# Will this change to a Trainium2 kernel pass its check?

The kernel runs 3 model parts in a row (falcon3, mt5d, qwen306) on the 8 cores of one Trainium2 chip. It is written with Tile and Bass and kept as a source tree under src/, which a build step joins into one file. The check builds it, runs it in the instruction-level simulator with the race detector on, and compares the outputs with a reference. The source before the change passes.

## The change

~~~diff
--- a/src/common/softmax.py
+++ b/src/common/softmax.py
@@ -7,14 +7,15 @@
 def exps(k, out, rows, m, scale, total, after):
     k.A.wait(after)
     return k.A.up(k.act.activation(out, rows, ACT.Exp, bias=m, scale=scale, accum_out=total))
-def divide(k, rows, total, after, other=None, line=None):
+def inverse(k, total, after, other=None):
     k.V.wait(after)
     if other is not None:
         k.V.wait(k.V.up(k.dve.tensor_tensor(total, total, other, ALU.add)))
-    inverse = k.V.up(k.dve.reciprocal(total, total))
+    return k.V.up(k.dve.reciprocal(total, total))
+def divide(k, rows, inverses, after, line=None):
+    line = line or k.V
+    line.wait(after)
     if line is k.A:
-        k.A.wait(inverse)
-        return k.A.up(k.act.activation(rows, rows, ACT.Copy, scale=total))
-    k.V.wait(inverse)
-    return k.V.up(k.dve.tensor_scalar(rows, rows, total, None, ALU.mult))
+        return k.A.up(k.act.activation(rows, rows, ACT.Copy, scale=inverses))
+    return k.V.up(k.dve.tensor_scalar(rows, rows, inverses, None, ALU.mult))
 
--- a/src/falcon3/down.py
+++ b/src/falcon3/down.py
@@ -30,6 +30,9 @@
             mm = matmul(k, i, j)
         p.tile_in[i] = k.P.up(mm)
         move(k, i, k.bank[i % 4], p.tile_in[i])
-def send(k, i):
-    k.x.scatter(k.f.part_in[i][:], k.f.part[i][:], "R p S f -> S p R f")
+def send(k):
+    k.x.scatter(k.f.part_in[0][:], k.f.part[0][:], "R p S f -> S p R f")
+def send_rest(k, lo, hi):
+    cols = slice(32 * (lo - MT5), 32 * (hi - MT5))
+    k.x.scatter(k.f.part_in[1][:, :, cols], k.f.part[1][:, :, cols], "R p S f -> S p R f")
 
--- a/src/mt5d/attention.py
+++ b/src/mt5d/attention.py
@@ -14,7 +14,7 @@
 def exps(k, g, full):
     p = k.m
     rows = k.bank[3 + g][:, 0:192]
-    m, r = p.small[:, 2 * g:2 * g + 1], p.small[:, 2 * g + 1:2 * g + 2]
+    m, r = p.small[:, g:g + 1], p.small[:, 3 + g:4 + g]
     k.V.wait(full)
     ready = softmax.shift(k, m, SCALE, k.V.up(k.dve.reduce_max(m, rows, X)))
     return softmax.exps(k, p.p[g][:], rows, m, SCALE, r, ready)
@@ -24,7 +24,7 @@
     k.P.wait(rows)
     for u in range(2):
         full = k.pe.transpose(b[0:96, 128 * u:128 * u + 128], p.p[g][:, 96 * u:96 * u + 96], k.c.ident[:])
-    line, copy = (k.V, k.dve.tensor_copy) if g == 1 else (k.A, k.act.copy)
+    line, copy = (k.A, k.act.copy) if g == 1 else (k.V, k.dve.tensor_copy)
     line.wait(k.P.up(full))
     return line.up(copy(p.pT[g][:], b[0:96, 0:256].rearrange("p (u n) -> p u n", u=2)))
 def run(k):
@@ -33,7 +33,8 @@
     full = [scores(k, g) for g in range(3)]
     done = [exps(k, g, full[g]) for g in range(3)]
     qkv.turn_v(k)
-    rows = [softmax.divide(k, p.p[g][:], p.small[:, 2 * g + 1:2 * g + 2], done[g]) for g in range(3)]
+    total = softmax.inverse(k, p.small[:, 3:6], done[2])
+    rows = [softmax.divide(k, p.p[g][:], p.small[:, 3 + g:4 + g], total, k.A if g == 1 else None) for g in range(3)]
     turns = [turned(k, g, rows[g]) for g in range(3)]
     b = k.bank[7]
     k.P.wait(p.v_in)
--- a/src/mt5d/cross.py
+++ b/src/mt5d/cross.py
@@ -5,50 +5,48 @@
 from src.mt5d.config import GROUPS, SCALE
 def scores(k, g):
     p = k.m
-    b = (k.bank[2 * g], k.bank[2 * g + 1])
     k.P.wait(p.qk_in)
     for head, token, n, row in GROUPS[g]:
         half = slice(64 * head, 64 * head + 64)
-        for u, lo, hi in ((0, 0, 512), (1, 512, 640)):
-            mm = k.pe.matmul(b[u][row:row + n, 0:hi - lo], p.qk[half, 0, token:token + n], p.ck[half, lo:hi], start=True, stop=True)
+        for bank, lo, hi in ((g, 0, 512), (3 + g, 512, 640)):
+            mm = k.pe.matmul(k.bank[bank][row:row + n, 0:hi - lo], p.qk[half, 0, token:token + n], p.ck[half, lo:hi], start=True, stop=True)
     return k.P.up(mm)
 def exps(k, g, full):
     p = k.m
-    b = (k.bank[2 * g], k.bank[2 * g + 1])
-    m, r, m2, r2 = (p.small[:, 4 * g + i:4 * g + i + 1] for i in range(4))
+    b = (k.bank[g], k.bank[3 + g][:, 0:128])
+    m, m2, r, r2 = (p.small[:, 3 * i + g:3 * i + g + 1] for i in range(4))
     k.V.wait(full)
     k.dve.reduce_max(m, b[0][:], X)
-    ready = softmax.shift(k, m, SCALE, k.V.up(k.dve.reduce_max(m2, b[1][:, 0:128], X)), m2)
+    ready = softmax.shift(k, m, SCALE, k.V.up(k.dve.reduce_max(m2, b[1], X)), m2)
     softmax.exps(k, p.cp[g][:, 0:512], b[0][:], m, SCALE, r, ready)
-    return softmax.exps(k, p.cp[g][:, 512:640], b[1][:, 0:128], m, SCALE, r2, ready)
-def turned(k, g, rows, free):
+    return softmax.exps(k, p.cp[g][:, 512:640], b[1], m, SCALE, r2, ready)
+def turned(k, g, rows):
     p = k.m
-    b = k.bank[6 + g % 2].bitcast(BF16)
-    k.P.wait(rows, free)
+    b = k.bank[g].bitcast(BF16)
+    k.P.wait(rows)
     for t in range(5):
         full = k.pe.transpose(b[:, 128 * t:128 * t + 128], p.cp[g][:, 128 * t:128 * t + 128], k.c.ident[:])
-    k.V.wait(k.P.up(full))
-    return k.V.up(k.dve.tensor_copy(p.cpT[g][:], b[:, 0:640].rearrange("p (t n) -> p t n", t=5)))
+    line, copy = (k.A, k.act.copy) if g == 1 else (k.V, k.dve.tensor_copy)
+    line.wait(k.P.up(full))
+    return line.up(copy(p.cpT[g][:], b[:, 0:640].rearrange("p (t n) -> p t n", t=5)))
 def run(k):
     p = k.m
     k.P.wait(*p.w_in["wcq"])
     p.qk_in = qkv.factored(k, p.qk[:, 0:1, :], k.bank[6], 1, qkv.product(k, p.wcq, k.bank[6]))
     full = [scores(k, g) for g in range(3)]
-    exp = [exps(k, g, full[g]) for g in range(3)]
-    memory.values(k, (6, 7), k.A, k.act.copy)
-    rows = [softmax.divide(k, p.cp[g][:], p.small[:, 4 * g + 1:4 * g + 2], exp[g], p.small[:, 4 * g + 3:4 * g + 4], k.A if g == 1 else None)
-            for g in range(3)]
-    turns = []
-    for g in range(3):
-        turns.append(turned(k, g, rows[g], turns[0] if g == 2 else p.cv_in))
-    b = k.bank[0]
-    k.P.wait(exp[0], p.cv_in)
+    done = [exps(k, g, full[g]) for g in range(3)]
+    memory.values(k, (6, 7), k.V, k.dve.tensor_copy)
+    total = softmax.inverse(k, p.small[:, 6:9], done[2], p.small[:, 9:12])
+    rows = [softmax.divide(k, p.cp[g][:], p.small[:, 6 + g:7 + g], total, k.A if g == 1 else None) for g in range(3)]
+    turns = [turned(k, g, rows[g]) for g in range(3)]
+    b = k.bank[3]
+    k.P.wait(p.cv_in)
     for g in range(3):
         k.P.wait(turns[g])
         for head, token, n, row in GROUPS[g]:
             for t in range(5):
                 mm = k.pe.matmul(b[64 * head:64 * head + 64, token:token + n], p.cv[:, t, 64 * head:64 * head + 64],
                                  p.cpT[g][:, t, row:row + n], start=t == 0, stop=t == 4, skip_group_check=True)
-    k.A.wait(k.P.up(mm))
-    p.mix_in = k.A.up(k.act.copy(p.mix[:], b[:, 0:192]))
+    k.V.wait(k.P.up(mm))
+    p.mix_in = k.V.up(k.dve.tensor_copy(p.mix[:], b[:, 0:192]))
 
--- a/src/mt5d/out.py
+++ b/src/mt5d/out.py
@@ -10,14 +10,14 @@
         for i in range(2):
             mm = k.pe.matmul(b[:, 192 * i:192 * i + 192], w[:, pairs(2 * u + i)], p.mix[:], start=i == 0, stop=True, skip_group_check=True)
         full = k.P.up(mm)
-        out = p.part[:, :, 2 * u:2 * u + 2, :]
-        src = b[:, 0:384].rearrange("p (i s n) -> p s i n", i=2, s=8)
-        if u == 1:
-            k.A.wait(full)
-            k.A.up(k.act.activation(out, src, ACT.Copy, scale=flag))
-        else:
-            k.V.wait(full)
-            k.V.up(k.dve.tensor_scalar(out, src, flag, None, ALU.mult))
+        for i in range(2):
+            out, src = p.part[:, :, 2 * u + i, :], b[:, 192 * i:192 * i + 192].rearrange("p (s n) -> p s n", s=8)
+            if u == 0 or u == 2 and i == 0:
+                k.V.wait(full)
+                free = k.V.up(k.dve.tensor_scalar(out, src, flag, None, ALU.mult))
+            else:
+                k.A.wait(full, free if u == 2 else None)
+                k.A.up(k.act.activation(out, src, ACT.Copy, scale=flag))
 def send(k):
     k.x.scatter(k.m.part_in[:], k.m.part[:].rearrange("p s i n -> p s (i n)"), "R p S f -> S p R f")
 def take(k, bank, x):
--- a/src/qwen306/attention.py
+++ b/src/qwen306/attention.py
@@ -29,7 +29,7 @@
     ready = softmax.shift(k, m, SCALE, k.V.up(k.dve.reduce_max(m, b[:], X)), m2)
     softmax.exps(k, p.p[:, 0:512], b[:], m, SCALE, r, ready)
     exps = softmax.exps(k, p.p[:, 512:528], p.s2[:], m, SCALE, r2, ready)
-    return softmax.divide(k, p.p[:], r, exps, r2)
+    return softmax.divide(k, p.p[:], r, softmax.inverse(k, r, exps, r2))
 def mixed(k, done):
     p, c = k.q, k.c
     b = k.bank[0].bitcast(BF16)
--- a/src/qwen306/plan.py
+++ b/src/qwen306/plan.py
@@ -6,7 +6,7 @@
         B = a.region("B1")
         self.v_past = B.take("q_v_past", [128, 16, 4, 128], BF16, (F_FFN2 + 1, Q_ATT))
         self.k_rows = B.take("q_k_rows", [128, 16, 4, 128], BF16, (F_FFN2 + 1, Q_QKV))
-        self.kT = a.region("C", 16).take("q_kT", [128, 16, 512], BF16, (M_FFN, Q_ATT))
+        self.kT = a.region("A", 24).take("q_kT", [128, 16, 512], BF16, (M_CO, Q_ATT))
         C = a.region("C")
         self.gate, self.up = (C.take("q_" + n, [128, 8, 384], BF16, (M_FFN, Q_FFN)) for n in ("gate", "up"))
         self.sum1 = a.region("X").take("q_sum1", [128, 8, 128], BF16, (M_CO, Q_OUT))
--- a/src/schedule.py
+++ b/src/schedule.py
@@ -64,7 +64,7 @@
         ffn.finish(k, lambda: tables(k, SILU))
         down.first(k)
         down.product(k, (4, 5))
-    down.send(k, 0)
+    down.send(k)
 def mt5d(k):
     p = k.m
     with Section(k):
@@ -98,42 +98,43 @@
     with Section(k):
         out.take(k, 4, k.f.y0T[:, 0:6, 0:24])
         p.norm.begin(p.x[:], "mt5d_g_c", p.x_in, p.h)
+        down.product(k, (12,))
         q_attention.zeros(k)
     qkv.send(k)
     with Section(k):
         p.norm.factors(k.bank[5])
         memory.keys(k, (1, 2))
     qkv.send_factors(k)
+    down.send_rest(k, 6, 12)
     with Section(k):
         k.w.hold_sent(p.h)
         q_load.keys(k, 0, 8)
         q_load.front(k, "qk")
-        down.product(k, (12, 13))
     with Section(k):
         cross.run(k)
-        out.parts(k, "wco", (1, 2, 3))
+        out.parts(k, "wco", (4, 5, 6))
     out.send(k)
     with Section(k):
         k.w.hold_sent(p.part)
         q_load.front(k, "v")
         q_load.values(k, 0, 1)
-        down.product(k, (14, 15))
-        k.turner.run(k, 2, (5, 6, 7))
-    down.send(k, 1)
+        down.product(k, (13,))
+        k.turner.run(k, 5, (5, 6, 7))
     with Section(k):
         out.take(k, 5, p.x[:])
         p.norm.begin(p.x[:], "mt5d_g_m", p.x_in, p.h)
+        down.product(k, (14,))
     qkv.send(k)
     with Section(k):
-        p.norm.factors(k.bank[2])
+        p.norm.factors(k.bank[1])
         tables(k, GELU)
-        k.turner.run(k, 2, (4, 6, 7))
+        down.product(k, (15,))
     qkv.send_factors(k)
+    down.send_rest(k, 12, 16)
     with Section(k):
         k.w.hold_sent(p.h)
         q_load.values(k, 1, 6)
-        k.turner.run(k, 4, (5, 6, 7))
-        reduce.add_up(k, 1, 4, k.V)
+        k.turner.run(k, 6, (5, 6, 7))
     with Section(k):
         m_ffn.run(k)
     m_ffn.send_next(k)
@@ -146,11 +147,9 @@
         q_load.values(k, 6, 8)
         q_load.rest(k)
         warm(k, 5, 2)
-        k.turner.run(k, 8, (0, 1, 2, 3))
-        reduce.rows(k, (5, 6))
-    reduce.send(k)
+        k.turner.run(k, 5, (0, 1, 2, 3))
+        reduce.add_up(k, 1, 7, k.V)
     k.is_first = k.sp_rank == 0
-    reduce.store(k)
     with Section(k):
         q_qkv.take_x(k, 4)
         warm(k, 7, 4)
@@ -164,8 +163,10 @@
     q_ffn.send(k, p.sum1, p.part[0])
     with Section(k):
         m_reduce.run(k, (3, 4))
-        warm(k, 7, 4)
+        reduce.rows(k, (0, 1))
     m_reduce.send(k)
+    reduce.send(k)
+    reduce.store(k)
     with Section(k):
         p.x_in = q_ffn.total(k, p.sum1, 5, p.x, p.x0)
         p.norm.begin(p.x[:], "qwen306_g_m", p.x_in, p.h)
@@ -192,7 +193,7 @@
     q.norm = Columns(k, q_config.TILES, q_config.SEQ, q_config.DIM, q.sq, q.r)
     k.turner = cache.Turner(k)
     into = (*f.mix_all, *f.x1_all, f.ssq_all, f.x1_own, *f.part_in, m.h_all, m.r_all, m.part_in, m.next_in, q.sum1, q.sum2)
-    k.x = Exchange(k, 22, [t[:] for t in into] + [t[:, :] for t in (k.y0_all, k.y1_all)])
+    k.x = Exchange(k, 23, [t[:] for t in into] + [t[:, :] for t in (k.y0_all, k.y1_all)])
     with tc.manual_schedule():
         falcon3(k)
         mt5d(k)
~~~

## Review

The diff joins the softmax totals of three groups into one reciprocal over p.small[:, 3:6] and p.small[:, 6:9], and moves q_kT to region A at 24. Where are small, GROUPS, kT and the region calls set, and with what shapes and lifetimes?

~~~text
$ grep -rnE 'GROUPS|small|region\(|kT\b|memset|\.take\("' src
src/qwen306/plan.py:6:        B = a.region("B1")
src/qwen306/plan.py:7:        self.v_past = B.take("q_v_past", [128, 16, 4, 128], BF16, (F_FFN2 + 1, Q_ATT))
src/qwen306/plan.py:8:        self.k_rows = B.take("q_k_rows", [128, 16, 4, 128], BF16, (F_FFN2 + 1, Q_QKV))
src/qwen306/plan.py:9:        self.kT = a.region("C", 16).take("q_kT", [128, 16, 512], BF16, (M_FFN, Q_ATT))
src/qwen306/plan.py:10:        C = a.region("C")
src/qwen306/plan.py:11:        self.gate, self.up = (C.take("q_" + n, [128, 8, 384], BF16, (M_FFN, Q_FFN)) for n in ("gate", "up"))
src/qwen306/plan.py:12:        self.sum1 = a.region("X").take("q_sum1", [128, 8, 128], BF16, (M_CO, Q_OUT))
src/qwen306/plan.py:13:        self.sum2 = a.region("B0", 29.5).take("q_sum2", [128, 8, 128], BF16, (M_CO, Q_OUT))
src/qwen306/plan.py:14:        A = a.region("A")
src/qwen306/plan.py:16:        self.wq = A.take("q_wq", [128, 8, 256], BF16, late)
src/qwen306/plan.py:17:        self.wk = A.take("q_wk", [128, 8, 128], BF16, late)
src/qwen306/plan.py:18:        self.wv = A.take("q_wv", [128, 8, 128], BF16, late)
src/qwen306/plan.py:19:        self.wo = A.take("q_wo", [128, 2, 1024], BF16, late)
src/qwen306/plan.py:20:        self.down = A.take("q_down", [128, 3, 1024], BF16, late)
src/qwen306/plan.py:21:        E = a.region("E", 0, 8)
src/qwen306/plan.py:23:        self.qpad = E.take("q_qpad", [128, 16, 32], BF16, live)
src/qwen306/plan.py:24:        self.qrow = E.take("q_qrow", [128, 4, 32], BF16, live)
src/qwen306/plan.py:25:        self.x = E.take("q_x", [128, 8, 16], F32, live)
src/qwen306/plan.py:26:        self.x0 = E.take("q_x0", [128, 8, 16], BF16, live)
src/qwen306/plan.py:27:        self.h = E.take("q_h", [128, 8, 16], BF16, live)
src/qwen306/plan.py:28:        self.sq = E.take("q_sq", [128, 8, 16], BF16, live)
src/qwen306/plan.py:29:        self.r = E.take("q_r", [128, 16], F32, live)
src/qwen306/plan.py:30:        self.col = E.take("q_col", [16, 1], F32, live)
src/qwen306/plan.py:31:        self.u, self.usq, self.ur, self.t = (E.take("q_" + n, [128, 48], F32, live) for n in ("u", "usq", "ur", "t"))
src/qwen306/plan.py:32:        self.q = E.take("q_q", [128, 16, 2], BF16, live)
src/qwen306/plan.py:33:        self.k = E.take("q_k", [128, 16], BF16, live)
src/qwen306/plan.py:34:        self.v = E.take("q_v", [16, 128], BF16, live)
src/qwen306/plan.py:35:        self.s2 = E.take("q_s2", [128, 16], F32, live)
src/qwen306/plan.py:36:        self.small = E.take("q_small", [128, 8], F32, live)
src/qwen306/plan.py:37:        self.p = E.take("q_p", [128, 528], BF16, live)
src/qwen306/plan.py:38:        self.pT = E.take("q_pT", [128, 5, 32], BF16, live)
src/qwen306/plan.py:39:        self.mix = E.take("q_mix", [128, 2, 16], BF16, live)
src/qwen306/plan.py:41:        self.g = E.take("q_g", [128, 2, 48], F32, live)
src/qwen306/plan.py:42:        self.act = E.take("q_act", [128, 48], F32, live)
src/qwen306/plan.py:43:        self.hid = E.take("q_hid", [128, 3, 16], BF16, live)
src/qwen306/plan.py:44:        S = a.region("S", 13, 5)
src/qwen306/plan.py:45:        self.y2T = S.take("q_y2T", [128, 8, 16], BF16, (Q_FFN, Q_OUT))
src/qwen306/plan.py:46:        self.y2r = S.take("q_y2r", [16, 1024], BF16, (Q_FFN, Q_OUT))
src/qwen306/attention.py:7:    k.pool.memset(p.qrow[:], 0.0)
src/qwen306/attention.py:8:    k.pool.memset(p.sum2[:], 0.0)
(139 lines in all)
~~~

The last result was cut at 40 of 139 lines: src/qwen306/plan.py:9 shows kT at region C offset 16 from M_FFN, but GROUPS and the mt5d tile small were not among them. Which rows does GROUPS give each group, how is mt5d small placed and written, and which regions hold mt5d tiles?

~~~text
$ grep -rnE 'GROUPS *=|small|region\(|HEADS|memset|\.take\("' src/mt5d
src/mt5d/cross.py:18:    m, r, m2, r2 = (p.small[:, 4 * g + i:4 * g + i + 1] for i in range(4))
src/mt5d/cross.py:39:    rows = [softmax.divide(k, p.cp[g][:], p.small[:, 4 * g + 1:4 * g + 2], exp[g], p.small[:, 4 * g + 3:4 * g + 4], k.A if g == 1 else None)
src/mt5d/config.py:7:GROUPS = (((0, 0, 128, 0),), ((0, 128, 64, 0), (1, 0, 64, 64)), ((1, 64, 128, 0),))
src/mt5d/plan.py:6:        A = a.region("A", 24, 15)
src/mt5d/plan.py:7:        self.mem = A.take("m_mem", [128, 5, 768], BF16, (F_DOWN, M_CROSS))
src/mt5d/plan.py:8:        self.memT = A.take("m_memT", [128, 6, 640], BF16, (F_DOWN, M_CROSS))
src/mt5d/plan.py:9:        D = a.region("D")
src/mt5d/plan.py:11:            setattr(self, n, D.take("m_" + n, [128, 6, 128], BF16, (F_FRONT, M_CROSS)))
src/mt5d/plan.py:13:            setattr(self, n, D.take("m_" + n, [128, 768], BF16, (F_FRONT, M_CO)))
src/mt5d/plan.py:14:        self.ck = D.take("m_ck", [128, 640], BF16, (F_FRONT, M_CROSS))
src/mt5d/plan.py:15:        self.cv = D.take("m_cv", [128, 5, 128], BF16, (F_FRONT, M_CROSS))
src/mt5d/plan.py:16:        B = a.region("B0")
src/mt5d/plan.py:17:        self.gate = B.take("m_gate", [128, 6, 256], BF16, (F_FFN2, M_FFN))
src/mt5d/plan.py:18:        self.up = B.take("m_up", [128, 6, 256], BF16, (F_FFN2, M_FFN))
src/mt5d/plan.py:19:        self.down = B.take("m_down", [128, 2, 768], BF16, (F_FFN2, M_FFN))
src/mt5d/plan.py:20:        self.h_all = B.take("m_h_all", [128, 8, 144], BF16, (M_QKV, M_FFN))
src/mt5d/plan.py:21:        self.r_all = B.take("m_r_all", [128, 8, 24], F32, (M_QKV, M_FFN))
src/mt5d/plan.py:22:        self.part_in = B.take("m_part_in", [128, 8, 144], BF16, (M_SELF, Q_ATT))
src/mt5d/plan.py:23:        self.next_in = B.take("m_next_in", [128, 8, 96], BF16, (M_FFN, Q_QKV))
src/mt5d/plan.py:24:        self.part = B.take("m_part", [128, 8, 6, 24], BF16, (M_SELF, Q_ATT))
src/mt5d/plan.py:25:        self.next = B.take("m_next", [128, 6, 16], BF16, (M_FFN, Q_ATT))
src/mt5d/plan.py:26:        self.hid = B.take("m_hid", [128, 2, 192], BF16, (M_FFN, M_FFN))
src/mt5d/plan.py:29:        self.y1T = B.take("m_y1T", [128, 6, 24], BF16, (M_OUT, Q_ATT))
src/mt5d/plan.py:30:        self.y1r = B.take("m_y1r", [24, 768], BF16, (M_OUT, Q_ATT))
src/mt5d/plan.py:31:        S = a.region("S", 4, 4)
src/mt5d/plan.py:33:        self.x = S.take("m_x", [128, 6, 24], F32, live)
src/mt5d/plan.py:34:        self.h = S.take("m_h", [128, 6, 24], BF16, live)
src/mt5d/plan.py:35:        self.sq = S.take("m_sq", [128, 6, 24], BF16, live)
src/mt5d/plan.py:36:        self.r = S.take("m_r", [128, 24], F32, live)
src/mt5d/plan.py:37:        self.small = S.take("m_small", [128, 16], F32, live)
src/mt5d/plan.py:38:        self.qk = S.take("m_qk", [128, 2, 192], BF16, live)
src/mt5d/plan.py:39:        self.mix = S.take("m_mix", [128, 192], BF16, live)
src/mt5d/plan.py:40:        S = a.region("S", 13, 8)
src/mt5d/plan.py:41:        self.vT = S.take("m_vT", [128, 192], BF16, (M_QKV, M_SELF))
src/mt5d/plan.py:42:        self.v = S.take("m_v", [96, 2, 128], BF16, (M_QKV, M_SELF))
src/mt5d/plan.py:46:        S = a.region("S", 13, 8)
src/mt5d/attention.py:17:    m, r = p.small[:, 2 * g:2 * g + 1], p.small[:, 2 * g + 1:2 * g + 2]
src/mt5d/attention.py:36:    rows = [softmax.divide(k, p.p[g][:], p.small[:, 2 * g + 1:2 * g + 2], done[g]) for g in range(3)]
~~~

src/mt5d/config.py:7 gives every group rows 0 to 128, and src/mt5d/plan.py:6-8 puts mem and memT at region A offset 24 until M_CROSS, beneath the new kT. How does region place tiles and check lifetimes, in which order stand the phases, and what falcon3 tiles use region A?

~~~text
$ grep -rnE 'def region|class Arena|M_CROSS|M_CO\b|Q_ATT *=|region\("A"|def take|"A":|"C":|A=|class Turner|class Exchange|class Section|part_in|y[01]_all' src
src/schedule.py:194:    into = (*f.mix_all, *f.x1_all, f.ssq_all, f.x1_own, *f.part_in, m.h_all, m.r_all, m.part_in, m.next_in, q.sum1, q.sum2)
src/schedule.py:195:    k.x = Exchange(k, 22, [t[:] for t in into] + [t[:, :] for t in (k.y0_all, k.y1_all)])
src/qwen306/plan.py:2:from src.common.stages import F_FFN2, M_CO, M_FFN, M_SELF, Q_ATT, Q_FFN, Q_OUT, Q_QKV
src/qwen306/plan.py:12:        self.sum1 = a.region("X").take("q_sum1", [128, 8, 128], BF16, (M_CO, Q_OUT))
src/qwen306/plan.py:13:        self.sum2 = a.region("B0", 29.5).take("q_sum2", [128, 8, 128], BF16, (M_CO, Q_OUT))
src/qwen306/plan.py:14:        A = a.region("A")
src/qwen306/plan.py:22:        live = (M_CO, Q_OUT)
src/qwen306/cache.py:2:class Turner:
src/qwen306/qkv.py:4:def take_x(k, bank):
src/common/stages.py:2:M_QKV, M_SELF, M_MID, M_CROSS, M_CO, M_FFN, M_OUT = range(8, 15)
src/common/arena.py:3:REGIONS = {"K": 7, "A": 48, "B0": 32, "B1": 32, "C": 32, "D": 15, "E": 18, "S": 21, "X": 2.5}
src/common/arena.py:11:class Arena:
src/common/arena.py:29:    def region(self, name, at=0.0, size=None):
src/common/arena.py:38:    def take(self, name, shape, dtype, live):
src/common/lines.py:44:class Section:
src/common/exchange.py:10:class Exchange:
src/common/kernel.py:23:        self.y0_all = nc.dram_tensor("y0_all", [256, 2048], BF16)
src/common/kernel.py:24:        self.y1_all = nc.dram_tensor("y1_all", [192, 768], BF16)
src/mt5d/reduce.py:7:    k.V.wait(added(k, b, lambda s: p.part_in[:, s, :], 144))
src/mt5d/reduce.py:17:    k.x.to_first(k.y1_all[:, :], lambda r: k.y1_all[24 * r:24 * r + 24, :], k.m.y1r[:])
src/mt5d/reduce.py:19:    k.sp.dma_start(out=k.outs[1][:, :], in_=k.y1_all[:, :], cond=k.is_first)
src/mt5d/plan.py:2:from src.common.stages import F_DOWN, F_DOWN2, F_FFN2, F_FRONT, M_CO, M_CROSS, M_FFN, M_OUT, M_QKV, M_SELF, Q_ATT, Q_QKV
src/mt5d/plan.py:6:        A = a.region("A", 24, 15)
src/mt5d/plan.py:7:        self.mem = A.take("m_mem", [128, 5, 768], BF16, (F_DOWN, M_CROSS))
src/mt5d/plan.py:8:        self.memT = A.take("m_memT", [128, 6, 640], BF16, (F_DOWN, M_CROSS))
src/mt5d/plan.py:11:            setattr(self, n, D.take("m_" + n, [128, 6, 128], BF16, (F_FRONT, M_CROSS)))
src/mt5d/plan.py:13:            setattr(self, n, D.take("m_" + n, [128, 768], BF16, (F_FRONT, M_CO)))
src/mt5d/plan.py:14:        self.ck = D.take("m_ck", [128, 640], BF16, (F_FRONT, M_CROSS))
src/mt5d/plan.py:15:        self.cv = D.take("m_cv", [128, 5, 128], BF16, (F_FRONT, M_CROSS))
src/mt5d/plan.py:22:        self.part_in = B.take("m_part_in", [128, 8, 144], BF16, (M_SELF, Q_ATT))
src/mt5d/plan.py:47:        self.cp = [S.take(f"m_cp{g}", [128, 640], BF16, (M_CROSS, M_CROSS)) for g in range(3)]
src/mt5d/plan.py:48:        self.cpT = [S.take(f"m_cpT{g}", [128, 5, 128], BF16, (M_CROSS, M_CROSS)) for g in range(3)]
src/mt5d/out.py:22:    k.x.scatter(k.m.part_in[:], k.m.part[:].rearrange("p s i n -> p s (i n)"), "R p S f -> S p R f")
src/mt5d/out.py:23:def take(k, bank, x):
src/mt5d/out.py:25:    k.V.wait(added(k, k.bank[bank], lambda s: p.part_in[:, s, :], 144))
src/falcon3/down.py:34:    k.x.scatter(k.f.part_in[i][:], k.f.part[i][:], "R p S f -> S p R f")
src/falcon3/reduce.py:9:    line.wait(added(k, b, lambda s: p.part_in[i][:, s, :], n, x1))
src/falcon3/reduce.py:24:    k.x.to_first(k.y0_all[:, :], lambda r: k.y0_all[32 * r:32 * r + 32, :], k.f.y0r[:])
src/falcon3/reduce.py:26:    got = k.y0_all[:, :].rearrange("(r j) d -> r j d", r=8)
src/falcon3/plan.py:2:from src.common.stages import F_ATT, F_DOWN, F_FFN, F_FFN2, F_FRONT, F_WO, F_WO2, M_CO, M_FFN, M_MID, M_OUT, M_QKV, M_SELF, Q_FFN, Q_OUT
(45 lines in all)
~~~

The last result shows the stage order M_QKV, M_SELF, M_MID, M_CROSS, M_CO, M_FFN, M_OUT at src/common/stages.py:2, but not the falcon3 users of region A. From the schedule hunks of the diff: what stands before and after the moved down.product, turner.run, add_up and send calls?

~~~text
$ cat -n src/schedule.py | sed -n '66,145p'
66	        down.product(k, (4, 5))
67	    down.send(k, 0)
68	def mt5d(k):
69	    p = k.m
70	    with Section(k):
71	        k.w.hold_sent(k.f.part[0])
72	        m_load.self_attention(k)
73	        qkv.masks(k)
74	        down.product(k, (6, 7))
75	    with Section(k):
76	        tables(k, LN_EXP)
77	        qkv.begin(k, reduce.add_up(k, 0, 4, k.V))
78	        down.product(k, (8,))
79	    qkv.send(k)
80	    with Section(k):
81	        p.norm.factors(k.bank[5])
82	        down.product(k, (9,))
83	    qkv.send_factors(k)
84	    with Section(k):
85	        k.w.hold_sent(p.h)
86	        m_load.memory(k)
87	        m_load.memory_columns(k, "ck")
88	        m_load.ffn(k)
89	        down.product(k, (10, 11))
90	    with Section(k):
91	        m_attention.run(k)
92	        out.parts(k, "wo", (0, 1, 2))
93	    out.send(k)
94	    with Section(k):
95	        k.w.hold_sent(p.part)
96	        m_load.cross_attention(k)
97	        memory.turn(k, (5, 6, 7, 0, 3))
98	    with Section(k):
99	        out.take(k, 4, k.f.y0T[:, 0:6, 0:24])
100	        p.norm.begin(p.x[:], "mt5d_g_c", p.x_in, p.h)
101	        q_attention.zeros(k)
102	    qkv.send(k)
103	    with Section(k):
104	        p.norm.factors(k.bank[5])
105	        memory.keys(k, (1, 2))
106	    qkv.send_factors(k)
107	    with Section(k):
108	        k.w.hold_sent(p.h)
109	        q_load.keys(k, 0, 8)
110	        q_load.front(k, "qk")
111	        down.product(k, (12, 13))
112	    with Section(k):
113	        cross.run(k)
114	        out.parts(k, "wco", (1, 2, 3))
115	    out.send(k)
116	    with Section(k):
117	        k.w.hold_sent(p.part)
118	        q_load.front(k, "v")
119	        q_load.values(k, 0, 1)
120	        down.product(k, (14, 15))
121	        k.turner.run(k, 2, (5, 6, 7))
122	    down.send(k, 1)
123	    with Section(k):
124	        out.take(k, 5, p.x[:])
125	        p.norm.begin(p.x[:], "mt5d_g_m", p.x_in, p.h)
126	    qkv.send(k)
127	    with Section(k):
128	        p.norm.factors(k.bank[2])
129	        tables(k, GELU)
130	        k.turner.run(k, 2, (4, 6, 7))
131	    qkv.send_factors(k)
132	    with Section(k):
133	        k.w.hold_sent(p.h)
134	        q_load.values(k, 1, 6)
135	        k.turner.run(k, 4, (5, 6, 7))
136	        reduce.add_up(k, 1, 4, k.V)
137	    with Section(k):
138	        m_ffn.run(k)
139	    m_ffn.send_next(k)
140	    out.send(k)
141	def qwen306(k):
142	    p = k.q
143	    with Section(k):
144	        tables(k, LN_EXP)
145	        k.w.hold_sent(k.m.next)
~~~

The hunks' surroundings showed the old turns 2, 2, 4 and the one send of part[1] after products 12 to 15. Hazards: kT over live bytes, banks shared by cross, norm and products, the split scatter's arrival count against 22 or 23, and part_in[1] read early. From the diff's Exchange(k, 23): how does it number and wait for arrivals?

~~~text
$ cat -n src/common/exchange.py | sed -n '1,80p'
1	from concourse import mybir
2	from concourse.libnrt import ArmIdentity, get_dma_mask_from_physical
3	ARMS = 128
4	def core_of(arm, rank):
5	    first = int(arm) - int(arm) % 8
6	    chip = [ArmIdentity(first + q, n=ARMS) for q in range(8)]
7	    return next(a.pa for a in chip if a.logical % 8 == rank)
8	def route(arm, source, target):
9	    return get_dma_mask_from_physical(core_of(arm, source).phys, core_of(arm, target).phys)
10	class Exchange:
11	    def __init__(self, k, sems, shared):
12	        self.tc = k.tc
13	        self.block = k.tc.collective(replica_groups=[list(range(8))], sems=sems, shared_outs=shared)
14	        self.cc = self.block.__enter__()
15	        self.free = list(self.cc.sems)
16	    def send(self, dst, src, late, **pattern):
17	        sem = self.free.pop(0)
18	        arrival = sem, self.cc.remote_dma_broadcast_einops(dst, src, remote_sem=sem, **pattern), dst
19	        if late:
20	            return arrival
21	        self.arrive(arrival)
22	    def arrive(self, arrival, block=False):
23	        sem, inc, dst = arrival
24	        self.cc.wait_inc(sem, inc, acquire=[dst], block_collective=block)
25	    def gather(self, dst, src, pattern, late=False):
26	        return self.send(dst, src, late, repeat=pattern)
27	    def scatter(self, dst, src, pattern):
28	        self.send(dst, src, False, rearrange=pattern)
29	    def to_first(self, dst, slot, src):
30	        sem = self.free.pop(0)
31	        for arm in self.tc.SwitchCoreId([mybir.EngineType.Pool], n=ARMS):
32	            rank, target = arm.logical % 8, core_of(arm, 0)
33	            self.cc.remote_dma(slot(rank), src, remote_sem=sem, pid=target.pnc, routing_id=target.rid,
34	                               dma_engine_mask=route(arm, rank, 0))
35	            if rank == 0:
36	                self.cc.wait_inc(sem, sum(route(arm, r, 0).bit_count() for r in range(8)), acquire=[dst])
37	    def close(self):
38	        self.block.__exit__(None, None, None)
~~~

src/common/exchange.py:17 and 30 pop one semaphore per send, and line 24 names the sent dst slice in acquire=, so each split half has its own semaphore. The first send into part_in[1] now stands before cross.run. From the diff's k.f.part_in: in which region and from which stage do part_in[1], part[1] and the region A tiles live?

~~~text
$ cat -n src/falcon3/plan.py | sed -n '1,70p'
1	from src.common.arena import BF16, F32
2	from src.common.stages import F_ATT, F_DOWN, F_FFN, F_FFN2, F_FRONT, F_WO, F_WO2, M_CO, M_FFN, M_MID, M_OUT, M_QKV, M_SELF, Q_FFN, Q_OUT
3	EARLY = (F_FRONT, F_FRONT)
4	class Plan:
5	    def __init__(self, a):
6	        self.tile_in = {}
7	        self.ffn_in = {}
8	        A = a.region("A")
9	        self.x_rows = A.take("f_x_rows", [128, 2, 2048], BF16, EARLY)
10	        self.xT = A.take("f_xT", [128, 16, 256], BF16, EARLY)
11	        self.wq, self.wk, self.wv = (A.take(f"f_w{n}", [128, 16, 256], BF16, EARLY) for n in "qkv")
12	        self.wo = A.take("f_wo", [128, 16, 256], BF16, (F_FRONT, F_WO2))
13	        B = a.region("B0"), a.region("B1")
14	        self.gate, self.up = ([r.take(f"f_{n}{g}", [128, 4, 1024], BF16, (F_FRONT, F_FFN)) for g in range(4)] for r, n in zip(B, ("gate", "up")))
15	        self.down = a.region("C").take("f_down", [128, 8, 2048], BF16, (F_FFN, M_CO))
16	        E = a.region("E")
17	        self.mix_all = [E.take(f"f_mix_all{t}", [128, 8, 256], BF16, (F_ATT, F_WO2)) for t in range(2)]
18	        self.x1_all = [E.take(f"f_x1_all{t}", [128, 8, 256], BF16, (F_WO, F_FFN2)) for t in range(2)]
19	        self.x1_own = E.take("f_x1_own", [128, 8, 64], BF16, (F_WO2, Q_FFN))
20	        self.ssq_all = E.take("f_ssq_all", [8, 256], F32, (F_WO, F_FFN))
21	        self.part_in = [a.region(r, at).take(f"f_part_in{i}", [128, 8, n], BF16, live) for i, (r, at, n, live) in enumerate((
22	            ("E", 0, 192, (F_DOWN, M_QKV)), ("A", 40, 320, (M_CO, Q_FFN))))]
23	        self.part = [a.region("E", 8 + 3 * i).take(f"f_part{i}", [128, 8, n], BF16, (F_DOWN, last)) for i, (n, last) in enumerate((
24	            (192, M_SELF), (320, Q_FFN)))]
25	        self.junk = a.region("E", 8).take("f_junk", [128, 2048], BF16, EARLY)
26	        S = a.region("S", 0, 8)
27	        self.q, self.k, self.v = (S.take(f"f_{n}", [128, 2, 256], BF16, (F_FRONT, F_ATT)) for n in "qkv")
28	        self.mix = [S.take(f"f_mix{t}", [128, 256], BF16, (F_ATT, F_WO2)) for t in range(2)]
29	        self.x_ownT = S.take("f_x_ownT", [128, 2, 256], BF16, (F_FRONT, F_WO2))
30	        self.rbc = S.take("f_rbc", [128, 256], F32, (F_FRONT, F_FFN2))
31	        self.small = S.take("f_small", [128, 16], F32, (F_FRONT, F_FFN))
32	        F = a.region("S", 8, 9)
33	        self.t1, self.t2 = (F.take(f"f_t{i}", [128, 2, 256], F32, EARLY) for i in (1, 2))
34	        self.cos, self.sin = (F.take(f"f_{n}", [128, 256], F32, EARLY) for n in ("cos", "sin"))
35	        self.cos_rows, self.sin_rows = (F.take(f"f_{n}_rows", [128, 2, 128], BF16, EARLY) for n in ("cos", "sin"))
36	        self.diag = F.take("f_diag", [128, 2, 128], F32, EARLY)
37	        self.gain, self.gain_raw = F.take("f_gain", [128, 16], F32, EARLY), F.take("f_gain_raw", [128, 16], BF16, EARLY)
38	        W = a.region("S", 8, 8)
39	        self.x1f = [W.take(f"f_x1f{t}", [128, 2, 128], F32, (F_WO, F_FFN)) for t in range(2)]
40	        self.x1g = [W.take(f"f_x1g{t}", [128, 256], BF16, (F_WO, F_FFN)) for t in range(2)]
41	        self.sq = [W.take(f"f_sq{t}", [128, 256], BF16, (F_WO, F_WO2)) for t in range(2)]
42	        self.x1b = W.take("f_x1b", [128, 8, 64], BF16, (F_WO, F_FFN))
43	        self.ssq = W.take("f_ssq", [1, 256], F32, (F_WO, F_FFN))
44	        self.diag2 = W.take("f_diag2", [128, 2, 128], F32, (F_WO, F_FFN))
45	        T = a.region("S", 17, 4)
46	        self.p = [T.take(f"f_p{t}", [128, 256], BF16, (F_ATT, F_ATT)) for t in range(2)]
47	        self.pT = [T.take(f"f_pT{t}", [128, 2, 128], BF16, (F_ATT, F_ATT)) for t in range(2)]
48	        self.x_own = a.region("S", 19).take("f_x_own", [128, 2, 256], BF16, (F_FRONT, F_ATT))
49	        self.hid = a.region("S", 0).take("f_hid", [128, 8, 256], BF16, (F_FFN, M_CO))
50	        self.act = [a.region("S", 4 + 3 * t).take(f"f_act{t}", [128, 256], F32, (F_FFN, F_FFN2)) for t in range(2)]
51	        self.glu = [a.region("S", 16 + 2 * t).take(f"f_glu{t}", [128, 2, 256], F32, (F_FFN, F_FFN2)) for t in range(2)]
52	        Y = a.region("S", 8, 5)
53	        self.y0T = Y.take("f_y0T", [128, 16, 32], BF16, (F_DOWN, Q_OUT))
54	        self.y0r = Y.take("f_y0r", [32, 2048], BF16, (M_OUT, Q_OUT))
~~~

src/falcon3/plan.py:21-22 puts part_in[1] at region A offset 40, where wo (line 12, until F_WO2) lay before, and kT at 24 holds 16 KiB up to 40. Bank order remains: product 12 follows memory.turn on bank 0. From Section in src/common/lines.py:44: is a section a barrier, and does wait accept None?

~~~text
$ cat -n src/common/lines.py | sed -n '1,80p'
1	class Counter:
2	    def __init__(self, k, name):
3	        self.k, self.sem, self.n, self.base, self.clocks = k, k.tc.alloc_semaphore(name), 0, 0, {}
4	        k.counters.append(self)
5	    def up(self, ins, by=1, line=None):
6	        ins.then_inc(self.sem, by)
7	        self.n += by
8	        self.clocks[self.n] = dict(line.seen)
9	        return self, self.n
10	def implies(mark, other):
11	    (who, n), (c, m) = mark, other
12	    return n >= m if who is c else who.clocks[n].get(c, 0) >= m
13	class Line(Counter):
14	    def __init__(self, k, eng, name):
15	        super().__init__(k, name)
16	        self.eng, self.seen, self.name, self.open = eng, {}, name, set()
17	    def up(self, ins):
18	        mark = super().up(ins, 1, self)
19	        for touched in self.open:
20	            self.k.section.touch(mark, *touched)
21	        self.open = set()
22	        return mark
23	    def wait(self, *marks):
24	        for m in marks:
25	            if m is None:
26	                continue
27	            who, n = m
28	            if n > who.base and n > self.seen.get(who, 0):
29	                self.eng.wait_ge(who.sem, n - who.base)
30	                for c, v in (*who.clocks[n].items(), (who, n)):
31	                    self.seen[c] = max(v, self.seen.get(c, 0))
32	class Engine:
33	    def __init__(self, line):
34	        self.line = line
35	    def __getattr__(self, name):
36	        method, line = getattr(self.line.eng, name), self.line
37	        def call(*args, **kw):
38	            named = (("out" if i == 0 else "", a) for i, a in enumerate(args))
39	            for key, a in (*named, *kw.items()):
40	                if hasattr(a, "tensor"):
41	                    line.open.add((a.tensor.name, key in ("out", "accum_out")))
42	            return method(*args, **kw)
43	        return call
44	class Section:
45	    def __init__(self, k):
46	        self.k, self.done, self.last = k, {}, {}
47	    def __enter__(self):
48	        for c in self.k.counters:
49	            c.base = c.n
50	        self.body = self.k.tc.tile_critical(done=self.done)
51	        self.body.__enter__()
52	        self.k.section = self
53	        return self
54	    def touch(self, mark, name, writes):
55	        who, n = mark
56	        self.last.setdefault((name, writes), {})[who] = n
57	    def marks(self, name):
58	        found = dict(self.last.get((name, True), {}))
59	        if not (found and name in self.k.arena.constants):
60	            for who, n in self.last.get((name, False), {}).items():
61	                found[who] = max(n, found.get(who, 0))
62	        found = list(found.items())
63	        return [m for m in found if not any(implies(o, m) for o in found if o is not m)]
64	    def __exit__(self, *exc):
65	        if exc[0] is None:
66	            for c in self.k.counters:
67	                if c.n > c.base:
68	                    self.done[c.sem, c.n - c.base] = []
69	                assert not getattr(c, "open", None), f"{c.name}: no mark behind the uses of {c.open}"
70	            for name in dict.fromkeys(name for name, _ in self.last):
71	                for who, n in self.marks(name):
72	                    self.done.setdefault((who.sem, n - who.base), []).append(self.k.arena.tensors[name][:])
73	        self.k.section = None
74	        return self.body.__exit__(*exc)
~~~

src/common/lines.py:25-26 lets wait skip None, 47-50 resets bases for each section and 66-72 hands each counter that advanced in the section and each touched tensor to tile_critical; whether that is a barrier those lines did not show. From k.turner.run in the diff and class Turner in src/qwen306/cache.py:2: what do runs of 5, 6 and 5 wait for, and which banks and kT slices do they write?

~~~text
$ cat -n src/qwen306/cache.py | sed -n '1,60p'
1	from src.common.arena import BF16
2	class Turner:
3	    def __init__(self, k):
4	        self.next = 0
5	    def run(self, k, count, banks):
6	        p, free = k.q, {}
7	        for i in range(count):
8	            b, bank = self.next, banks[i % len(banks)]
9	            self.next += 1
10	            ps = k.bank[bank].bitcast(BF16)
11	            k.P.wait(free.get(bank), p.w_in["k_rows"][b // 2])
12	            for t in range(4):
13	                full = k.pe.transpose(ps[:, 128 * t:128 * t + 128], p.k_rows[:, b, t, :], k.c.ident[:])
14	            line, copy = (k.A, k.act.copy) if b % 5 in (1, 3) else (k.V, k.dve.tensor_copy)
15	            line.wait(k.P.up(full))
16	            free[bank] = line.up(copy(p.kT[:, b, :], ps[:, 0:512]))
17	        return list(free.values())
~~~

From the hunk in src/falcon3/down.py: which engine moves each product, which wait guards bank i % 4 before the matmul of products 12 to 15, and which slice of part[1] does each move write?

~~~text
$ cat -n src/falcon3/down.py | sed -n '1,40p'
1	from src.common.tokens import pairs
2	from src.falcon3.config import MT5
3	def move(k, i, b, full):
4	    p = k.f
5	    line, copy = (k.V, k.dve.tensor_copy) if i % 2 else (k.A, k.act.copy)
6	    line.wait(full)
7	    part, first = (p.part[0], 0) if i < MT5 else (p.part[1], MT5)
8	    for at, n in ((0, 24), (24, 8)):
9	        src = b[:, 8 * at:8 * at + 8 * n].rearrange("p (s n) -> p s n", s=8)
10	        to = 32 * (i - first) + at
11	        last = copy(part[:, :, to:to + n], src)
12	    p.bank_free[i % 4] = line.up(last)
13	def matmul(k, i, j):
14	    p = k.f
15	    k.P.wait(p.hid_in[j], p.down_in[j])
16	    return k.pe.matmul(k.bank[i % 4][:, 0:256], p.down[:, j, pairs(i)], p.hid[:, j, :], start=j == 0, stop=j == 7)
17	def first(k):
18	    p = k.f
19	    k.P.wait(*(p.bank_free[i] for i in range(4)))
20	    for j in range(8):
21	        for i in range(4):
22	            mm = matmul(k, i, j)
23	            if j == 7:
24	                move(k, i, k.bank[i], k.P.up(mm))
25	def product(k, tiles):
26	    p = k.f
27	    for i in tiles:
28	        k.P.wait(p.bank_free[i % 4])
29	        for j in range(8):
30	            mm = matmul(k, i, j)
31	        p.tile_in[i] = k.P.up(mm)
32	        move(k, i, k.bank[i % 4], p.tile_in[i])
33	def send(k, i):
34	    k.x.scatter(k.f.part_in[i][:], k.f.part[i][:], "R p S f -> S p R f")
~~~

src/falcon3/down.py:28 passes bank_free of the same bank to wait and line 8-11 writes 32 columns per tile, so slices 0:192 and 192:320 match tiles 6-11 and 12-15. From send_rest's sliced scatter and the 23 semaphores: where do the libraries lay down remote_dma_broadcast_einops, collective and wait_inc, and what do they demand?

~~~text
$ grep -rnE 'def (remote_dma_broadcast_einops|_?remote_dma\w*|collective|wait_inc|tile_critical)|num_elem.*512|assert.*(sems|rearrange|repeat|contig|512|256)' lib/concourse
(library or docs, not printed)
~~~

The grep pointed to lib/concourse/bass.py:811 and integration.py:7088, but showed no rule on slices or counts for this send; that stays open. The diff moves cross onto banks g and 3+g and swaps engines in turned. Which banks do self-attention, memory.values, factored and out use, and which waits let a bank be rewritten?

~~~text
$ grep -rnE 'bank|free|P\.wait|cv_in|qk_in|mix_in' src/mt5d
src/mt5d/reduce.py:4:def run(k, banks):
src/mt5d/reduce.py:6:    b = k.bank[banks[0]]
src/mt5d/reduce.py:9:    b = k.bank[banks[1]].bitcast(BF16)
src/mt5d/reduce.py:10:    k.P.wait(total)
src/mt5d/cross.py:8:    b = (k.bank[2 * g], k.bank[2 * g + 1])
src/mt5d/cross.py:9:    k.P.wait(p.qk_in)
src/mt5d/cross.py:17:    b = (k.bank[2 * g], k.bank[2 * g + 1])
src/mt5d/cross.py:24:def turned(k, g, rows, free):
src/mt5d/cross.py:26:    b = k.bank[6 + g % 2].bitcast(BF16)
src/mt5d/cross.py:27:    k.P.wait(rows, free)
src/mt5d/cross.py:34:    k.P.wait(*p.w_in["wcq"])
src/mt5d/cross.py:35:    p.qk_in = qkv.factored(k, p.qk[:, 0:1, :], k.bank[6], 1, qkv.product(k, p.wcq, k.bank[6]))
src/mt5d/cross.py:43:        turns.append(turned(k, g, rows[g], turns[0] if g == 2 else p.cv_in))
src/mt5d/cross.py:44:    b = k.bank[0]
src/mt5d/cross.py:45:    k.P.wait(exp[0], p.cv_in)
src/mt5d/cross.py:47:        k.P.wait(turns[g])
src/mt5d/cross.py:53:    p.mix_in = k.A.up(k.act.copy(p.mix[:], b[:, 0:192]))
src/mt5d/memory.py:2:def turn(k, banks):
src/mt5d/memory.py:5:    k.P.wait(*p.w_in["mem"])
src/mt5d/memory.py:6:    for t, bank in enumerate(banks):
src/mt5d/memory.py:7:        b = k.bank[bank].bitcast(BF16)
src/mt5d/memory.py:13:def keys(k, banks):
src/mt5d/memory.py:15:    k.P.wait(*p.memT_in, *p.w_in["wck"])
src/mt5d/memory.py:16:    for bank, lo, hi, line, copy in ((banks[0], 0, 512, k.V, k.dve.tensor_copy), (banks[1], 512, 640, k.A, k.act.copy)):
src/mt5d/memory.py:17:        b = k.bank[bank]
src/mt5d/memory.py:22:def values(k, banks, line, copy):
src/mt5d/memory.py:24:    k.P.wait(*p.memT_in, *p.w_in["wcv"])
src/mt5d/memory.py:25:    for bank, lo, hi in ((banks[0], 0, 4), (banks[1], 4, 5)):
src/mt5d/memory.py:26:        b = k.bank[bank]
src/mt5d/memory.py:32:        p.cv_in = line.up(copy(p.cv[:, lo:hi, :], b[:, 0:128 * (hi - lo)].rearrange("p (t n) -> p t n", n=128)))
src/mt5d/attention.py:8:    b = k.bank[3 + g]
src/mt5d/attention.py:9:    k.P.wait(p.qk_in)
src/mt5d/attention.py:16:    rows = k.bank[3 + g][:, 0:192]
src/mt5d/attention.py:23:    b = k.bank[g].bitcast(BF16)
src/mt5d/attention.py:24:    k.P.wait(rows)
src/mt5d/attention.py:38:    b = k.bank[7]
src/mt5d/attention.py:39:    k.P.wait(p.v_in)
src/mt5d/attention.py:41:        k.P.wait(turns[g])
src/mt5d/attention.py:47:    p.mix_in = k.V.up(k.dve.tensor_copy(p.mix[:], b[:, 0:192]))
src/mt5d/ffn.py:6:    k.P.wait(*p.w_in["gate"], *p.w_in["up"])
(58 lines in all)
~~~

src/mt5d/attention.py:8, 23 and 38 keep scores on banks 3 to 5, turns on 0 to 2 and mix on 7; src/mt5d/memory.py:24-32 leaves cv_in as the last mark on its line; factored's inside was not shown. For send_rest's slices, lib/concourse/bass.py:811 was named earlier: does the einops send accept strided column slices?

~~~text
$ cat -n lib/concourse/bass.py | sed -n '811,890p'
(library or docs, not printed)
~~~

The lines from lib/concourse/bass.py:811-846 forward both access patterns to a Rust base and showed no rule on strided slices, so that point stays open, as do the limit on semaphores and whether tile_critical is a barrier. The placements, bank waits and column counts that were read hold. Does the check agree that the kernel passes?

## Verdict

1. The change shares one reciprocal per attention, moves cross banks, puts kT in region A, splits the part[1] send and spreads products and turns.
2. Softmax: each GROUPS entry at src/mt5d/config.py:7 fills rows 0 to 128. The reciprocal waits for done[2], the last exponential on A; each divide waits for it.
3. Banks: cross turns rewrite banks 0 to 2, and the mix bank 3, behind rows that follow done[2]. Values stay on banks 6 and 7. Within a section, products wait on bank_free (src/falcon3/down.py:28); for a mark of an earlier section wait emits nothing (src/common/lines.py:28), so the moved products rest on what the sections hand to tile_critical. In out.parts, A waits for V where both read one bank; wait skips None (src/common/lines.py:25).
4. Memory: kT takes A 24 to 40, over mem and memT, which end at M_CROSS; part_in[1] starts at 40. Turns stand after cross.run on PE. Their counts 5+6+5 equal 2+2+4+8.
5. Send: columns 0:192 hold tiles 6 to 11, 192:320 tiles 12 to 15 (src/falcon3/down.py:8-11). Each send pops its own semaphore (src/common/exchange.py:17), so 23 fits one more send than 22. add_up follows both.
6. Open: strided slices inside the Rust send, the semaphore limit, the barrier of tile_critical, the insides of reduce.rows and q_load. The sliced send weighs most; its form matches the full send, so it is likely accepted and the kernel likely passes.

Forecast: passes.

## The check

~~~text
tile_stack_falcon3_mt5d_qwen306.py: 41 modules, 1690 lines
Relative error of output 0 in the simulator: 4.502e-03
Relative error of output 1 in the simulator: 7.270e-03
Relative error of output 2 in the simulator: 7.448e-03
1 passed
~~~

## What the pass rests on

The check passed with output errors of 4.5e-03 to 7.4e-03, but left open why. The placement of kT matters since products 14 and 15 now follow the first turns, and f_down lies in region C until M_CO. From src/common/arena.py:11: what does the arena check between tiles in one region, and by what?

~~~text
$ cat -n src/common/arena.py | sed -n '1,60p'
1	from concourse import mybir
2	KIB = 1024
3	REGIONS = {"K": 7, "A": 48, "B0": 32, "B1": 32, "C": 32, "D": 15, "E": 18, "S": 21, "X": 2.5}
4	F32, BF16 = mybir.dt.float32, mybir.dt.bfloat16
5	SIZE = {F32: 4, BF16: 2}
6	def row_bytes(shape, dtype):
7	    size = SIZE[dtype]
8	    for n in shape[1:]:
9	        size *= n
10	    return size
11	class Arena:
12	    def __init__(self, nc):
13	        self.nc, self.total = nc, int(sum(REGIONS.values()) * KIB)
14	        self.base = -(-nc._sbuf_addr_for_side(None) // 32) * 32
15	        self.slab = nc.alloc_sbuf_tensor("slab", [128, self.total], mybir.dt.uint8)
16	        self.taken, self.constants = [], set()
17	        self.bank = [nc.alloc_psum_tensor(f"bank{i}", [128, 512], F32) for i in range(8)]
18	        self.tensors = {b.name: b for b in self.bank}
19	    def place(self, name, shape, dtype, at, live):
20	        end = at + row_bytes(shape, dtype)
21	        assert at % 32 == 0 and end <= self.total, (name, at, end)
22	        for other, lo, hi, span in self.taken:
23	            apart = at >= hi or end <= lo or live[0] > span[1] or span[0] > live[1]
24	            assert apart, f"{name} {at}..{end} {live} meets {other} {lo}..{hi} {span}"
25	        self.taken.append((name, at, end, live))
26	        t = self.nc.alloc_sbuf_tensor_at(name, list(shape), dtype, offset=self.base + at)
27	        self.tensors[t.name] = t
28	        return t
29	    def region(self, name, at=0.0, size=None):
30	        names = list(REGIONS)
31	        start = int(sum(REGIONS[n] for n in names[:names.index(name)]) * KIB)
32	        end = start + int(REGIONS[name] * KIB)
33	        at = start + int(at * KIB)
34	        return Region(self, at, end if size is None else at + int(size * KIB))
35	class Region:
36	    def __init__(self, arena, at, end):
37	        self.arena, self.at, self.end = arena, at, end
38	    def take(self, name, shape, dtype, live):
39	        t = self.arena.place(name, shape, dtype, self.at, live)
40	        self.at += -(-row_bytes(shape, dtype) // 32) * 32
41	        assert self.at <= self.end, f"{name}: region over by {self.at - self.end}"
42	        return t
~~~

From Section in src/common/lines.py:50, which enters tile_critical: what do the library pages say about its ends?

~~~text
$ grep -rnE 'tile_critical|potentially conflicting with' docs
(library or docs, not printed)
~~~

src/common/arena.py:22-24 compares bytes and declared stages alone, so it cannot see that product 14 now reads f_down after the first five turns; the lines found in docs named done= at 02-tile.md:140 and did not by themselves settle the barrier. What does the check say when kT alone goes back to its old place and stages?

The placement of kT in region A keeps the first turns off f_down. The down weights fill region C, 32 KiB, and the changed schedule runs products 14 and 15 after the first five turns. With kT back at C offset 16, five turned slices of 1 KiB cover C 16 to 21, which hold rows j = 4 and part of j = 5 of f_down. The declared stages do not meet, so the arena accepts it. Product 14 should then read weights that another tensor overwrote, and the simulator should stop at that matmul.

~~~diff
--- a/src/qwen306/plan.py
+++ b/src/qwen306/plan.py
@@ -6,7 +6,7 @@
         B = a.region("B1")
         self.v_past = B.take("q_v_past", [128, 16, 4, 128], BF16, (F_FFN2 + 1, Q_ATT))
         self.k_rows = B.take("q_k_rows", [128, 16, 4, 128], BF16, (F_FFN2 + 1, Q_QKV))
-        self.kT = a.region("A", 24).take("q_kT", [128, 16, 512], BF16, (M_CO, Q_ATT))
+        self.kT = a.region("C", 16).take("q_kT", [128, 16, 512], BF16, (M_FFN, Q_ATT))
         C = a.region("C")
         self.gate, self.up = (C.take("q_" + n, [128, 8, 384], BF16, (M_FFN, Q_FFN)) for n in ("gate", "up"))
         self.sum1 = a.region("X").take("q_sum1", [128, 8, 128], BF16, (M_CO, Q_OUT))
~~~

Likely a bad read: the build should succeed, then a matmul of product 14 that reads f_down at j = 4 should be stopped with "potentially conflicting with" q_kT on the workers, likely with no deadlock and no refusal.

~~~text
tile_stack_falcon3_mt5d_qwen306.py: 41 modules, 1690 lines
E   concourse.bass_interp.WorkerFailure: Worker process crashed during simulation: 1 (exit code 1), 2 (exit code 1), 3 (exit code 1), 4 (exit code 1), 5 (exit code 1), 6 (exit code 1), 7 (exit code 1), 8 (exit code 1)
E   Worker 1 raised RuntimeError: Attempt to read data for sbuf tensor timed_kernel/f_down_123 (id: 36) accessed memory that's potentially conflicting with
E     - timed_kernel/q_kT_227 (debug: Some(OpDebugInfo(OpDebugInfoData { op_name: None, tensorizer_id: None, filename: Some("tile_stack_falcon3_mt5d_qwen306.py"), lineno: Some(29), bass_funcname: Some("common_arena__Arena.place"), kernel_name: Some("test_tile_stack_falcon3_mt5d_qwen306:timed_kernel"), 
E    [len(self.mem_ids) = 176]
E   caused by RuntimeError: in instruction I-2268: OpDebugInfo(OpDebugInfoData { op_name: None, tensorizer_id: None, filename: Some("tile_stack_falcon3_mt5d_qwen306.py"), lineno: Some(88), bass_funcname: Some("common_lines__Engine.__getattr__.<locals>.call"), kernel_name: Some("test_tile_stack_falcon3_mt5d_qwen306:timed_kernel"), 
E   (The other workers' errors are in this exception's `raised`, and on stderr.)
1 failed
~~~

## Why

In src/schedule.py the change puts products 14 and 15 behind the first five turns; the run of six turns follows product 15. So, in source order, five slices of q_kT come before the last two products that read f_down, which fills region C (src/falcon3/plan.py:15). The change places q_kT in region A at 24, and that version passed. With q_kT alone back at C offset 16, all eight workers crashed, and worker 1 reported a read of f_down potentially conflicting with q_kT. The message does not name the product, and the runs do not isolate the softmax, bank or split-send changes. Here q_kT over f_down held while every turn followed the last product and failed once two products followed five turns, while q_kT apart from f_down held with that later order.

Read before the verdict: src/schedule.py:66-145, src/common/exchange.py:1-80, src/falcon3/plan.py:1-70, src/common/lines.py:1-80, src/qwen306/cache.py:1-60, src/falcon3/down.py:1-40, lib/concourse/bass.py:811-890.
